# Will this change to a Trainium2 kernel pass its check?

The kernel runs 3 model parts in a row (loftr, citri, dsdec) on the 8 cores of one Trainium2 chip. It is written with Tile and Bass and kept as a source tree under src/, which a build step joins into one file. The check builds it, runs it in the instruction-level simulator with the race detector on, and compares the outputs with a reference. The source before the change passes.

## The change

~~~diff
--- a/src/citri/pair.py
+++ b/src/citri/pair.py
@@ -3,12 +3,12 @@
 HALF = 16
 def norm(k):
     with solo(k, "pair", k.a.h3[:], k.a.h3p[:]):
-        exchange.to_partner(k, k.pair.credit, k.mark.h3, 1, k.a.h3p[:], k.a.h3[:], k.pair.h3)
+        exchange.to_partner(k, ((k.mark.h3, 1),), k.a.h3p[:], k.a.h3[:], k.pair.h3, k.pair.credit)
         k.nc.gpsimd.nop().then_inc(k.mark.pair, 1)
     k.tc.no_sync_barrier()
 def parts(k, n):
     with solo(k, "parts", k.a.psend[:], k.a.precv[:]):
-        exchange.to_partner(k, None, k.act, n.act, k.a.precv[:], k.a.psend[:], k.pair.parts)
+        exchange.to_partner(k, ((k.pair.credit, HALF), (k.act, n.act)), k.a.precv[:], k.a.psend[:], k.pair.parts)
         k.nc.gpsimd.nop().then_inc(k.mark.parts, 1)
     k.tc.no_sync_barrier()
 
--- a/src/common/exchange.py
+++ b/src/common/exchange.py
@@ -7,14 +7,14 @@
             cc.wait_inc(recv, inc, acquire=[dst])
         return cc.last_trigger
 GATHER = dict(repeat="R p f -> S p R f")
-def to_partner(k, credit, ready, count, dst, src, there):
+def to_partner(k, ready, dst, src, there, credit=None):
     pool = k.nc.gpsimd
     for arm in pool.switch_core_id(n=CHIP_ARMS):
         other = target(arm, arm.logical % 8 ^ 1)
         assert engines(arm, arm.logical % 8 ^ 1) == 16
+        for sem, value in ready:
+            pool.wait_ge(sem, value)
+        pool.remote_dma(dst, src, remote_sem=there, local_sem=k.sent.pair, **other)
         if credit:
             pool.remote_sem_update(remote_sem=credit, local_sem=k.sent.pair, **other)
-            pool.wait_ge(credit, 16)
-        pool.wait_ge(ready, count)
-        pool.remote_dma(dst, src, remote_sem=there, local_sem=k.sent.pair, **other)
 
--- a/src/schedule.py
+++ b/src/schedule.py
@@ -28,7 +28,6 @@
         n = kv.activate(k, n, 0, p.pe)
         n = p = kv.project(k, n, 1, h)
         n = kv.activate(k, n, 1, p.pe)
-        consts.warm(k, 5, 26)
         n = kv.state(k, n, k.mark.state)
         n = query.project(k, n)
         n = load2.taps(k, n)
@@ -36,7 +35,7 @@
         n = load.columns(k, n)
         n = consts.means(k, n)
         n = state.blank(k, n)
-        consts.warm(k, 3, 44)
+        consts.warm(k, 3, 24)
         close(k, n, "state")
     return n
 def second(k, n):
~~~

## Review

No result has been printed yet; the change moves the credit handshake in exchange.to_partner and drops or shortens consts.warm. Which lines of src/ name pair, credit, parts, to_partner or warm?

~~~text
$ grep -rnE 'credit|to_partner|pair\.|warm\(|precv|psend|h3p|sent\.pair' src
src/citri/down.py:17:        nc.scalar.copy(a.psend[:, o, :], out).then_inc(k.act, 1)
src/citri/down.py:24:    nc.vector.wait_ge(k.pair.parts, HALF)
src/citri/down.py:28:        nc.vector.scalar_tensor_tensor(a.yT[:, o, :], a.f32(o)[:, 0:128], bias, a.precv[:, o, :], OP.add, OP.add, accum_out=a.ysum[:, o:o + 1]).then_inc(k.dve, 1)
src/citri/norm.py:11:    consts.warm(k, 2, 8)
src/citri/norm.py:15:    consts.warm(k, 6, 24)
src/citri/norm.py:20:    consts.warm(k, 6, 18)
src/citri/plan.py:7:    "ident gb2 h3p hidp psend wup wdown wgate wupg wuk wukT lat0 lat1 lat2 latT "
src/citri/plan.py:10:    "ones5 ident y0o vc2 hid2 precv wdown yT ysum ysb wsq lat3 lat4 lat5 latT "
src/citri/up.py:9:    x, hid, width = (a.h3, a.hid2, 129) if own else (a.h3p, a.hidp, 128)
src/citri/up.py:11:        nc.tensor.wait_ge(k.pair.h3, HALF)
src/citri/pair.py:5:    with solo(k, "pair", k.a.h3[:], k.a.h3p[:]):
src/citri/pair.py:6:        exchange.to_partner(k, k.pair.credit, k.mark.h3, 1, k.a.h3p[:], k.a.h3[:], k.pair.h3)
src/citri/pair.py:10:    with solo(k, "parts", k.a.psend[:], k.a.precv[:]):
src/citri/pair.py:11:        exchange.to_partner(k, None, k.act, n.act, k.a.precv[:], k.a.psend[:], k.pair.parts)
src/schedule.py:23:        consts.warm(k, 3, 60)
src/schedule.py:31:        consts.warm(k, 5, 26)
src/schedule.py:39:        consts.warm(k, 3, 44)
src/schedule.py:78:    pair.norm(k)
src/schedule.py:91:    pair.parts(k, n)
src/schedule.py:100:        consts.warm(k, 7, 16)
src/schedule.py:110:        consts.warm(k, 0, 22)
src/schedule.py:150:        consts.warm(k, 3, 24)
src/schedule.py:172:        consts.warm(k, 3, 32)
src/schedule.py:181:        consts.warm(k, 6, 24)
src/schedule.py:191:        k.nc.gpsimd.wait_ge(k.sent.pair, 48)
src/schedule.py:192:        consts.warm(k, 1, 30)
src/common/arena.py:28:    ("ub", [128, 8, 128], BF), ("c2", [128, 8, 128], BF), ("c2q", [128, 8, 128], BF), ("mu2", [128, 128], F32), ("rs3", [128, 128], F32), ("h3", [128, 8, 129], BF), ("gb2", [128, 8], F32), ("h3p", [128, 8, 129], BF),
src/common/arena.py:29:    ("hid2", [128, 8, 128], BF), ("hidp", [128, 8, 128], BF), ("precv", [128, 8, 128], BF), ("yT", [128, 8, 128], BF), ("ysum", [128, 8], F32), ("ysb", [128, 8], BF),
src/common/arena.py:40:PSEND = [("psend", [128, 8, 128], BF)]
src/common/arena.py:69:    put("psend", a, PSEND)
src/common/stream.py:4:    for i, (out, src, credits) in enumerate(loads, first):
src/common/stream.py:7:        for sem, value in credits:
src/common/consts.py:21:def warm(k, bank, count):
src/common/exchange.py:10:def to_partner(k, credit, ready, count, dst, src, there):
src/common/exchange.py:15:        if credit:
src/common/exchange.py:16:            pool.remote_sem_update(remote_sem=credit, local_sem=k.sent.pair, **other)
src/common/exchange.py:17:            pool.wait_ge(credit, 16)
src/common/exchange.py:19:        pool.remote_dma(dst, src, remote_sem=there, local_sem=k.sent.pair, **other)
src/common/kernel.py:23:        self.pair = sems("pair", "credit h3 parts", fresh=True)
src/loftr/norm.py:42:    consts.warm(k, 3, 12)
(44 lines in all)
~~~

The grep showed k.pair.credit in src/citri/pair.py line 6 and the parameter credit in src/common/exchange.py, and the warm calls touched stand at schedule.py lines 31 and 39. In what order does src/schedule.py place these warm calls?

~~~text
$ cat -n src/schedule.py | sed -n '1,60p'
1	from src.citri import conv, down, gate, pair, up
2	from src.citri import load as load2
3	from src.citri import norm as norm2
4	from src.citri import out as out2
5	from src.citri import plan as plan2
6	from src.common import consts, rows, stream
7	from src.common.kernel import START
8	from src.common.sections import close, section, solo
9	from src.dsdec import cache, context, final, latent, scores, vectors, weights
10	from src.dsdec import down as down3
11	from src.dsdec import load as load3
12	from src.dsdec import mlp as mlp3
13	from src.dsdec import oproj as oproj3
14	from src.dsdec import plan as plan3
15	from src.dsdec import query as query3
16	from src.loftr import kv, load, mlp, norm, oproj, out, query, state
17	from src.loftr import plan as plan1
18	def first(k):
19	    with section(k, "state", "01234567", plan1.STATE, ("state", 4, k.a.ssend[:])):
20	        load.start(k)
21	        n = consts.fixed(k, START)
22	        k.nc.tensor.wait_ge(k.dve, 1)
23	        consts.warm(k, 3, 60)
24	        n = h = norm.first(k, n)
25	        n = p = kv.project(k, n, 0, h)
26	        n = h = norm.second(k, n)
27	        n = kv.counts(k, n)
28	        n = kv.activate(k, n, 0, p.pe)
29	        n = p = kv.project(k, n, 1, h)
30	        n = kv.activate(k, n, 1, p.pe)
31	        consts.warm(k, 5, 26)
32	        n = kv.state(k, n, k.mark.state)
33	        n = query.project(k, n)
34	        n = load2.taps(k, n)
35	        n = load2.columns(k, n)
36	        n = load.columns(k, n)
37	        n = consts.means(k, n)
38	        n = state.blank(k, n)
39	        consts.warm(k, 3, 44)
40	        close(k, n, "state")
41	    return n
42	def second(k, n):
43	    a = k.a
44	    with section(k, "dense", "01234567", plan1.DENSE + plan2.DENSE,
45	                 ("h3", 1, a.h3[:]), ("y0r", 1, a.y0r[:])):
46	        stream.behind(k, 1)
47	        n = vectors.columns(k, n)
48	        n = mlp.bias(k, n)
49	        n = norm2.bias(k, n)
50	        n = conv.diagonals(k, n, range(8))
51	        n = state.total(k, n)
52	        n = query.mix(k, n)
53	        n = o = oproj.run(k, n)
54	        n = mlp.norm(k, n)
55	        n = mlp.up(k, n)
56	        n = vectors.turn(k, n)
57	        n = mlp.down(k, n)
58	        stream.run(k, plan1.WMUP, load.weights(k, "w_mup", "w_mdown"))
59	        stream.run(k, plan2.WUP, load2.second(k, o.pe))
60	        n = conv.edges(k, n)
~~~

The grep put pair.norm at schedule.py line 78 and pair.parts at line 91. What stands between those calls?

~~~text
$ cat -n src/schedule.py | sed -n '61,125p'
61	        load3.latent(k)
62	        n = c = conv.run(k, n)
63	        n = r = out.turn(k, n)
64	        n = vectors.blank(k, n)
65	        n = norm2.run(k, n, c.pe)
66	        k.nc.vector.wait_ge(k.dve, n.dve)
67	        k.nc.vector.nop().then_inc(k.mark.h3, 1)
68	        n = up.run(k, n, True)
69	        n = out.copy(k, n, r.pe)
70	        k.nc.vector.wait_ge(k.dve, n.dve)
71	        k.nc.vector.nop().then_inc(k.mark.y0r, 1)
72	        stream.run(k, plan3.WQ, load3.second(k))
73	        close(k, n, "dense")
74	    k.tc.no_sync_barrier()
75	    return n
76	def half(k, n):
77	    a = k.a
78	    pair.norm(k)
79	    with solo(k, "rows0", k.y0[:, :], a.y0r[:]):
80	        rows.send(k, out.places(k, k.y0), k.far.y0, k.sent.y0)
81	        k.nc.gpsimd.nop().then_inc(k.mark.rows0, 1)
82	    k.tc.no_sync_barrier()
83	    with section(k, "pair", "01234567", plan2.PAIR):
84	        n = vectors.pads(k, n)
85	        n = cache.keys(k, n, 4)
86	        n = cache.latents(k, n, 0, ((5, 6, 0), (7, 4, 0), (5, 6, 2)))
87	        n = up.run(k, n, False)
88	        n = down.partial(k, n)
89	        close(k, n, "pair")
90	    k.tc.no_sync_barrier()
91	    pair.parts(k, n)
92	    with solo(k, "y0", k.y0[:, :], k.a.y0r[:]):
93	        rows.keep(k, out.places(k, k.y0), k.own.y0)
94	        rows.landed(k, k.y0, k.far.y0, 3, (k.own.y0, 48), k.mark.y0)
95	    rows.store(k, k.y0, k.outs[0])
96	    with section(k, "down", "01234567", plan2.DOWN, ("gate", 3, a.e2s[:])):
97	        n = down.own(k, n)
98	        n = gate.squeeze(k, n, k.mark.gate)
99	        n = cache.latents(k, n, 3, ((3, 4, 0), (5, 6, 0), (1, 2, 0)))
100	        consts.warm(k, 7, 16)
101	        close(k, n, "down")
102	    return n
103	def third(k, n):
104	    a = k.a
105	    with section(k, "gate", "01234567", plan3.GATE, ("kvs", 1, a.kvs[:]), ("qs", 2, a.qs[:])):
106	        stream.behind(k, 2)
107	        stream.run(k, plan3.WGATE, load3.third(k))
108	        n = gate.excite(k, n)
109	        n = o = out2.own(k, n)
110	        consts.warm(k, 0, 22)
111	        n = gate.forward(k, n)
112	        n = query3.norm(k, n)
113	        n = q = query3.project(k, n, k.mark.kvs)
114	        n = query3.absorb(k, n, k.mark.qs)
115	        for sem, value in ((k.act, q.act), (k.dve, q.dve), (k.mark.qs, 2)):
116	            k.nc.tensor.wait_ge(sem, value)
117	        n = d = out2.rest(k, n)
118	        n = cache.rotary(k, n, (7, 3, 4))
119	        n = out2.turn(k, n, o.pool, d.dve)
120	        close(k, n, "gate")
121	    return n
122	def fourth(k, n):
123	    with section(k, "attend", "01234567", plan3.ATTEND, ("mixs", 1, k.a.mixs[:])):
124	        stream.behind(k, 3)
125	        stream.run(k, plan3.WUV, load3.fourth(k))
~~~

The grep named h3p at src/common/arena.py line 28 and precv at line 29. At which places and over which other tensors does the arena lay h3p, precv and psend?

~~~text
$ cat -n src/common/arena.py | sed -n '1,80p'
1	from src.common.ops import BF, F32
2	BASE, END = 16640, 229344
3	BANKS = 8
4	def lay(base, *items):
5	    out = {}
6	    for name, shape, dtype in items:
7	        size = 4 if dtype == F32 else 2
8	        for n in shape[1:]:
9	            size *= n
10	        out[name] = (base, shape, dtype)
11	        base += -(-size // 32) * 32
12	    return out, base
13	CONST = [
14	    ("ident", [128, 128], BF), ("ones5", [128, 128], BF), ("ones10", [128, 128], BF), ("ones11", [128, 128], BF),
15	    ("e0", [128, 182], BF), ("edge", [128, 4], F32), ("eps", [128, 2], F32), ("brow", [128, 4, 512], BF),
16	    ("vr1", [8, 128], BF), ("vr1b", [20, 128], BF), ("vc1", [128, 28], F32), ("vr2", [88, 128], BF), ("vr2b", [57, 128], BF), ("vc2", [128, 145], F32),
17	    ("vr3", [32, 128], BF), ("vc3", [128, 32], F32), ("turn", [64, 64], BF), ("gc", [6, 512], BF), ("whose", [96, 2, 6], BF), ("cs", [64, 2], F32), ("csb", [64, 2], BF),
18	]
19	ACT1 = [
20	    ("x", [128, 2, 512], BF), ("xh", [128, 2, 512], BF), ("st1", [128, 2, 6], F32), ("mv1", [128, 2, 2], F32), ("rs1", [128, 2], F32),
21	    ("hT", [128, 4, 182], BF), ("neg", [128, 2, 512], F32), ("ek", [128, 2, 512], BF), ("kk", [128, 2, 512], BF), ("vv", [128, 2, 4, 129], BF),
22	    ("ssend", [128, 4, 65], BF), ("sall", [128, 8, 260], BF), ("sn", [128, 4, 128], BF), ("sd", [128, 4, 128], BF),
23	    ("qT", [128, 4, 182], BF), ("mixT", [128, 4, 182], BF), ("x1b", [128, 4, 182], BF), ("c1", [128, 4, 182], BF), ("c1q", [128, 4, 182], BF),
24	    ("mu1", [128, 182], F32), ("rs2", [128, 182], F32), ("h2", [128, 4, 183], BF), ("gb1", [128, 8], F32), ("hid1", [128, 8, 182], BF),
25	]
26	KEEP = [("y0c", [128, 4, 182], BF), ("y0o", [128, 4, 160], BF), ("y0r", [128, 2, 512], BF)]
27	ACT2 = [
28	    ("ub", [128, 8, 128], BF), ("c2", [128, 8, 128], BF), ("c2q", [128, 8, 128], BF), ("mu2", [128, 128], F32), ("rs3", [128, 128], F32), ("h3", [128, 8, 129], BF), ("gb2", [128, 8], F32), ("h3p", [128, 8, 129], BF),
29	    ("hid2", [128, 8, 128], BF), ("hidp", [128, 8, 128], BF), ("precv", [128, 8, 128], BF), ("yT", [128, 8, 128], BF), ("ysum", [128, 8], F32), ("ysb", [128, 8], BF),
30	    ("e2s", [128, 73], BF), ("e2r", [128, 8, 73], BF), ("sq", [128, 4], F32), ("sqb", [128, 1], BF), ("gl", [128, 3, 8], F32),
31	    ("y1T", [128, 8, 128], BF), ("y1r", [128, 1024], BF),
32	]
33	ACT3 = [
34	    ("x3f", [128, 8, 48], F32), ("x3", [128, 8, 48], BF), ("x3q", [128, 8, 48], BF), ("xg", [128, 16, 48], BF), ("r3", [128, 48], F32), ("r3c", [48, 1], F32),
35	    ("qn", [128, 2, 48], BF), ("qr", [64, 2, 48], BF), ("qs", [128, 8, 10, 6], BF), ("qall", [128, 8, 10, 6], BF), ("qpad", [128, 5, 6, 32], BF),
36	    ("kvs", [48, 72], BF), ("kvall", [6, 8, 72], BF), ("latn", [6, 576], BF), ("lsq", [6, 4], F32), ("krt", [64, 6], BF),
37	    ("P", [96, 2, 513], BF), ("smx", [96, 2, 8], F32), ("PT", [128, 2, 4, 96], BF), ("pn", [96, 2, 6], BF), ("PTn", [6, 2, 96], BF), ("ctxT", [128, 4, 96], BF),
38	    ("y2T", [128, 16, 48], BF), *((f"y2r{q}", [48, 512], BF) for q in range(4)), ("rotT", [64, 6, 513], BF),
39	]
40	PSEND = [("psend", [128, 8, 128], BF)]
41	ACT3B = [
42	    ("mixs", [128, 16, 6], BF), ("mixall", [128, 8, 96], BF), ("os", [128, 2, 48], BF), ("oall", [128, 8, 96], BF),
43	    ("xn", [128, 16, 48], F32), ("xnq", [128, 16, 48], BF), ("xg2", [128, 16, 48], BF), ("r4", [128, 48], F32),
44	    ("gt", [128, 3, 48], F32), ("tt", [128, 3, 48], F32), ("ut", [128, 3, 48], F32), ("hid3", [128, 3, 48], BF), ("fs", [128, 96], BF),
45	]
46	W1 = [("wk", [128, 4, 512], BF), ("wv", [128, 4, 512], BF), ("wq", [128, 4, 512], BF), ("wo", [128, 4, 512], BF)]
47	W1B = [("wdown", [128, 8, 1024], BF)]
48	W1C = [("wo3", [128, 16, 256], BF), ("hidall", [128, 8, 144], BF), ("fall", [128, 8, 96], BF)]
49	W2 = [("wmup", [128, 4, 1024], BF), ("wmdown", [128, 8, 512], BF)]
50	W2B = [("wgate", [128, 16, 384], BF)]
51	W3 = [("wup", [128, 8, 1024], BF)]
52	W3B = [(f"wuv{b}", [128, 2048], BF) for b in range(4)]
53	W4 = [("wupg", [128, 16, 384], BF)]
54	DIAG = [("diag", [128, 8, 11, 128], BF)]
55	DIAGB = [("latT", [128, 6, 4, 513], BF)]
56	OWN = [("wq3", [128, 16, 384], BF), ("wsq", [128, 8, 128], BF), ("wex", [128, 1024], BF), *((f"lat{b}", [128, 4, 512], BF) for b in range(6)), ("rot", [128, 6, 4, 64], BF),
57	       ("wkv", [128, 16, 72], BF), ("wuk", [128, 4, 2, 128], BF), ("wukT", [128, 2, 512], BF)]
58	LATE = [("wdown3", [128, 24, 256], BF)]
59	def plan():
60	    spots, marks = {}, {}
61	    def put(mark, base, items, room=None):
62	        got, end = lay(base, *items)
63	        assert room is None or end <= base + room, (mark, end - base, room)
64	        spots.update(got)
65	        marks[mark] = end
66	        return end
67	    a = put("const", BASE, CONST)
68	    b = max(put("act1", a, ACT1), put("act3", a, ACT3))
69	    put("psend", a, PSEND)
70	    c = put("keep", b, KEEP)
71	    d = put("act2", c, ACT2)
72	    put("act3b", c, ACT3B, 12832)
73	    e = put("w1", d, W1)
74	    put("w1b", d, W1B, e - d)
75	    put("w1c", d, W1C, e - d)
76	    f = put("w2", e, W2)
77	    put("w2b", e, W2B, f - e)
78	    h = put("w3", f, W3)
79	    put("w3b", f, W3B, h - f)
80	    f = put("w4", h, W4)
~~~

The grep put warm at src/common/consts.py line 21, and the change drops or shortens two of its calls. What does warm write, into which PSUM bank, and does it move any semaphore count?

~~~text
$ cat -n src/common/consts.py | sed -n '1,60p'
1	import concourse.bass as bass
2	import numpy as np
3	from src.common.ops import AF, OP
4	from src.loftr.config import ROWS
5	from src.common import transposes
6	def fixed(k, n):
7	    nc, a = k.nc, k.a
8	    for t, v in ((a.ones5[:], 1 / 512), (a.brow[:], 0.0), (a.e0[:], 0.0)):
9	        nc.vector.memset(t, v).then_inc(k.dve, 1)
10	    nc.vector.wait_ge(k.dve, n.dve + 3)
11	    for t, v in ((a.e0[0:1, :], 1.0), (a.eps[:, 0:1], 1e-5), (a.eps[:, 1:2], 1e-6)):
12	        nc.vector.memset(t, v).then_inc(k.dve, 1)
13	    nc.gpsimd.memset(a.ident[:], 0.0).then_inc(k.pool, 1)
14	    nc.gpsimd.wait_ge(k.pool, n.pool + 1)
15	    nc.gpsimd.affine_select(out=a.ident[:], in_=a.ident[:], compare_op=OP.not_equal, fill=1.0, base=0, pattern=[[-1, 128]], channel_multiplier=1).then_inc(k.pool, 1)
16	    return n._replace(dve=n.dve + 6, pool=n.pool + 2)
17	def means(k, n):
18	    for t, v in ((k.a.ones10[:], 1 / 1024), (k.a.ones11[:], 1 / 2048)):
19	        k.nc.vector.memset(t, v).then_inc(k.dve, 1)
20	    return n._replace(dve=n.dve + 2)
21	def warm(k, bank, count):
22	    for i in range(count):
23	        k.nc.tensor.matmul(k.a.f32(bank)[:, 0:128], k.a.ones5[:], k.a.ones5[:], start=True, stop=True)
24	def edges(k, engine, pid):
25	    table = np.ones((8, 128, 4), np.float32)
26	    own = np.zeros(256, np.float32)
27	    for first, count, before, after in ROWS:
28	        own[first + before:first + count - after] = 1
29	    table[:, :, 0], table[:, :, 1] = own[:128], own[128:]
30	    table[0, :, 2] = 0
31	    table[7, :, 3] = 0
32	    masks = k.nc.inline_tensor(table, name="masks")
33	    engine.dma_start(out=k.a.edge[:], in_=masks[bass.ds(pid, 1), :, :].rearrange("o p f -> (o p) f")).then_inc(k.small.edge, 16)
34	def rows(engine, sem, tile, vectors):
35	    at = 0
36	    for v in vectors:
37	        flat = v.rearrange("(r c) -> r c", c=128) if len(v.shape) == 1 else v.rearrange("j (b c) -> (j b) c", c=128)
38	        engine.dma_start(out=tile[at:at + flat.shape[0], :], in_=flat).then_inc(sem, 16)
39	        at += flat.shape[0]
40	def turn(k, n, rows, count, bank, out):
41	    nc, a = k.nc, k.a
42	    transposes.turn(k, bank, ((rows[0:count, :], 0),)).then_inc(k.pe, 1)
43	    nc.scalar.wait_ge(k.pe, n.pe + 1)
44	    nc.scalar.activation(out=out, in_=a.bf(bank)[:, 0:count], func=AF.Copy).then_inc(k.act, 1)
45	    return n._replace(pe=n.pe + 1, act=n.act + 1)
~~~

consts.py lines 21 to 23 show that warm writes 128 columns of a PSUM bank with no semaphore step, so the next matter is who uses banks 3 and 5. Which lines of src/loftr name a bank?

~~~text
$ grep -rnE '\.f32\(|\.bf\(|bank' src/loftr
src/loftr/norm.py:30:        src = a.bf(4 * t + half)[:, b % 2 * 128:b % 2 * 128 + m]
src/loftr/query.py:12:            out = a.f32(4 + h)[:, (b % 2) * NP:(b % 2) * NP + NP]
src/loftr/query.py:17:        nc.vector.tensor_scalar(a.neg[:, h, 0:2 * NP], a.f32(4 + h)[:, 0:2 * NP], 0.0, None, OP.min).then_inc(k.dve, 1)
src/loftr/query.py:23:        nc.vector.scalar_tensor_tensor(a.qT[:, 2 * h:2 * h + 2, :].rearrange("p b c -> p (b c)"), a.f32(4 + h)[:, 0:2 * NP], 0.0, ek, OP.max, OP.add).then_inc(k.dve, 1)
src/loftr/query.py:28:        for i, (w, bank) in enumerate(((a.sd, 3), (a.sn, 1))):
src/loftr/query.py:33:                ins = nc.tensor.matmul(a.f32(bank + h)[:, (g % 2) * NP:(g % 2) * NP + NP], w[:, g, :], a.qT[:, g, :], start=True, stop=True)
src/loftr/query.py:37:        nc.scalar.activation(out=den, in_=a.f32(3 + h)[:, 0:2 * NP], func=AF.Ln, bias=a.eps[:, 1:2]).then_inc(k.act, 1)
src/loftr/query.py:42:        nc.vector.tensor_tensor(a.mixT[:, 2 * h:2 * h + 2, :].rearrange("p b c -> p (b c)"), a.f32(1 + h)[:, 0:2 * NP], den, OP.mult).then_inc(k.dve, 1)
src/loftr/kv.py:8:    for i, (w, sem, bank) in enumerate(((a.wk, k.small.keys, KEYS[t]), (a.wv, k.small.values, VALUES[t]))):
src/loftr/kv.py:9:        out = a.f32(bank)[:m, :]
src/loftr/kv.py:21:    p = a.f32(KEYS[t])[:m, :]
src/loftr/kv.py:28:    v = a.f32(VALUES[t])[:m, :].rearrange("p (g c) -> p g c", g=4)
src/loftr/kv.py:41:            out = a.f32(h)[:, (g % 2) * 129:(g % 2) * 129 + 129]
src/loftr/kv.py:44:        p = a.f32(h)[:, 0:258].rearrange("p (g c) -> p g c", g=2)
src/loftr/mlp.py:8:    half = [a.f32(5 + h)[:, 0:2 * NP].rearrange("p (b c) -> p b c", b=2) for h in range(2)]
src/loftr/mlp.py:32:        out = a.f32(1 + o % 4)
src/loftr/mlp.py:48:        out = a.f32(5 + o // 2)[:, at:at + NP]
src/loftr/mlp.py:55:        src = a.f32(5 + o // 2)[:, (o % 2) * NP:(o % 2) * NP + NP]
src/loftr/state.py:12:    out = a.f32(0)[:, 0:260]
src/loftr/out.py:12:        k.nc.vector.tensor_copy(k.a.y0r[:m, t, :], k.a.bf(4 + t)[:m, 0:512]).then_inc(k.dve, 1)
src/loftr/oproj.py:8:        return nc.tensor.matmul(a.f32(5 + b // 2)[:, at + cols.start:at + cols.stop], w, x, start=start, stop=stop, skip_group_check=True)
~~~

Arena lines 68 to 74 lay act2 after keep at b and under w1 at d, so act3b is the placement there that shares bytes with h3p. Which lines touch the act3b tiles?

~~~text
$ grep -rnE 'a\.(mixs|mixall|os|oall|xn|xnq|xg2|r4|gt|tt|ut|hid3|fs|ub|c2|c2q|mu2|rs3|gb2)\b|dma_start_transpose|getattr\(.*a,' src
src/citri/norm.py:9:            copy(a.ub[:, b, c], src).then_inc(sem, 1)
src/citri/norm.py:14:    n = norms.mean(k, n, a.ones10[:], 2, 128, [a.ub[:, b, :] for b in range(8)], a.mu2[:])
src/citri/norm.py:17:    n = norms.center(k, n, [(src, a.c2[:, b, c], a.mu2[:, c], m) for i in range(3) for src, b, c, m in conv.parts(a, i)],
src/citri/norm.py:18:                     [(a.c2[:, s, :], a.c2q[:, s, :], 2 * i + 2) for i, s in enumerate(spans)])
src/citri/norm.py:19:    n = norms.deviation(k, n, a.ones10[:], 3, 128, [(a.c2q[:, b, :], n.act - 2 + b // 3) for b in range(8)], a.eps[:, 1:2], a.rs3[:])
src/citri/norm.py:21:    return norms.scale(k, n, a.c2, a.rs3[:], a.h3, 128, a.vc2[:, VEC["g_a"]:VEC["g_a"] + 8])
src/citri/up.py:21:            nc.vector.tensor_tensor(a.gb2[:, o:o + 1], out[:, 128:129], a.vc2[:, at:at + 1], OP.add).then_inc(k.dve, 1)
src/citri/up.py:24:        nc.scalar.activation(out=hid[:, o, :], in_=out[:, 0:128], func=AF.Gelu_apprx_tanh, bias=a.gb2[:, o:o + 1]).then_inc(k.act, 1)
src/schedule.py:123:    with section(k, "attend", "01234567", plan3.ATTEND, ("mixs", 1, k.a.mixs[:])):
src/schedule.py:170:    with section(k, "project", "34", plan3.PROJECT, ("os", 1, k.a.os[:])):
src/schedule.py:176:    with section(k, "mlp", "2356", plan3.MLP, ("hid3", 1, k.a.hid3[:])):
src/dsdec/down.py:13:    nc.vector.tensor_copy(a.fs[:], a.f32(4)[:, 0:96]).then_inc(k.dve, 1)
src/dsdec/final.py:9:    places = [[(k.a.fall[:, r, :], k.a.fs[:])] for r in range(8)]
src/dsdec/final.py:15:    nc.vector.tensor_tensor(a.y2T[:, 0:2, :], a.fs[:].rearrange("p (i t) -> p i t", i=2), a.xn[:, 0:2, :], OP.add).then_inc(k.dve, 1)
src/dsdec/final.py:19:        nc.vector.tensor_tensor(a.y2T[:, at:end, :], o[:, at:end, :], a.xn[:, at:end, :], OP.add).then_inc(k.dve, 1)
src/dsdec/mlp.py:8:    o = a.oall[:].rearrange("p r (i t) -> p (r i) t", i=2)
src/dsdec/mlp.py:11:        nc.vector.tensor_tensor(a.xn[:, h, :], a.x3[:], o[:, h, :], OP.add).then_inc(k.dve, 1)
src/dsdec/mlp.py:14:        nc.scalar.activation(out=a.xnq[:, h, :], in_=a.xn[:, h, :], func=AF.Square).then_inc(k.act, 1)
src/dsdec/mlp.py:17:        nc.vector.tensor_tensor(a.xg2[:, h, :], a.xn[:, h, :], spread(g, 2, 48), OP.mult).then_inc(k.dve, 1)
src/dsdec/mlp.py:18:    product(k, a.f32(5)[:, 0:48], ((a.ones11[:], a.xnq[:, b, :], *[(k.act, n.act + b // 8 + 1)] * (b % 8 == 0)) for b in range(16))).then_inc(k.pe, 1)
src/dsdec/mlp.py:20:    nc.scalar.activation(out=a.r4[:], in_=a.f32(5)[:, 0:48], func=AF.Ln, bias=a.eps[:, 1:2]).then_inc(k.act, 1)
src/dsdec/mlp.py:22:    nc.scalar.activation(out=a.r4[:], in_=a.r4[:], func=AF.Exp, scale=-0.5).then_inc(k.act, 1)
src/dsdec/mlp.py:30:            ins = product(k, a.f32(bank)[:, o * 48:o * 48 + 48], ((block(w, i, o), a.xg2[:, i, :], *[(k.dve, n.dve - 1 + i // 8)] * (i % 8 == 0)) for i in range(16)))
src/dsdec/mlp.py:33:    for i, (out, bank) in enumerate(((a.gt, 2), (a.ut, 3))):
src/dsdec/mlp.py:35:        nc.vector.tensor_tensor(out[:], a.f32(bank)[:, 0:144].rearrange("p (o t) -> p o t", o=3), spread(a.r4[:], 1, 3), OP.mult).then_inc(k.dve, 1)
src/dsdec/mlp.py:37:    nc.scalar.activation(out=a.tt[:], in_=a.gt[:], func=AF.Tanh, scale=0.5).then_inc(k.act, 1)
src/dsdec/mlp.py:39:    nc.vector.scalar_tensor_tensor(a.tt[:], a.tt[:], 1.0, a.gt[:], OP.add, OP.mult).then_inc(k.dve, 1)
src/dsdec/mlp.py:41:    nc.vector.scalar_tensor_tensor(a.hid3[:], a.tt[:], 0.5, a.ut[:], OP.mult, OP.mult).then_inc(mark, 1)
src/dsdec/mlp.py:44:    return exchange.broadcast(k.tc, (k.a.hidall[:], k.a.hid3[:].rearrange("p o t -> p (o t)"), exchange.GATHER))
src/dsdec/context.py:33:    nc.vector.tensor_copy(a.mixs[:].rearrange("p h b -> p (h b)"), a.f32(2)[:, 0:96]).then_inc(mark, 1)
src/dsdec/oproj.py:5:    return exchange.broadcast(k.tc, (k.a.mixall[:], k.a.mixs[:].rearrange("p h b -> p (h b)"), exchange.GATHER))
src/dsdec/oproj.py:10:        ins = product(k, a.f32(4)[:, i * 48:i * 48 + 48], ((block(a.wo3, h, i), a.mixall[:, :, h * 6:h * 6 + 6]) for h in range(16)))
src/dsdec/oproj.py:13:    nc.vector.tensor_copy(a.os[:].rearrange("p i t -> p (i t)"), a.f32(4)[:, 0:96]).then_inc(mark, 1)
src/dsdec/oproj.py:16:    exchange.broadcast(k.tc, (k.a.oall[:], k.a.os[:].rearrange("p i t -> p (i t)"), exchange.GATHER))
~~~

The bank grep pointed to src/loftr/state.py for bank 0. Does state.total read the broadcast of all eight cores?

~~~text
$ cat -n src/loftr/state.py | sed -n '1,40p'
1	from src.common import exchange
2	from src.common.ops import AF
3	from src.common.gemm import product
4	def blank(k, n):
5	    k.nc.gpsimd.memset(k.a.sn[:], 0.0).then_inc(k.pool, 1)
6	    k.nc.gpsimd.memset(k.a.sd[:], 0.0).then_inc(k.pool, 1)
7	    return n._replace(pool=n.pool + 2)
8	def gather(k):
9	    exchange.broadcast(k.tc, (k.a.sall[:], k.a.ssend[:].rearrange("p g c -> p (g c)"), exchange.GATHER))
10	def total(k, n):
11	    nc, a = k.nc, k.a
12	    out = a.f32(0)[:, 0:260]
13	    product(k, out, ((a.ident[:], a.sall[:, r, :]) for r in range(8))).then_inc(k.pe, 1)
14	    p = out.rearrange("p (g c) -> p g c", g=4)
15	    nc.scalar.wait_ge(k.pe, n.pe + 1)
16	    nc.vector.wait_ge(k.pe, n.pe + 1)
17	    nc.scalar.activation(out=a.sd[0:64, :, 0:64], in_=p[0:64, :, 64:65].broadcast_to([64, 4, 64]), func=AF.Copy).then_inc(k.act, 1)
18	    nc.vector.tensor_copy(a.sd[64:128, :, 64:128], p[64:128, :, 0:1].broadcast_to([64, 4, 64])).then_inc(k.dve, 1)
19	    nc.scalar.activation(out=a.sn[0:64, :, 0:64], in_=p[0:64, :, 0:64], func=AF.Copy).then_inc(k.act, 1)
20	    nc.vector.tensor_copy(a.sn[64:128, :, 64:128], p[64:128, :, 1:65]).then_inc(k.dve, 1)
21	    return n._replace(pe=n.pe + 1, act=n.act + 2, dve=n.dve + 2)
~~~

The first grep showed src/citri/up.py line 11 waiting on k.pair.h3 for HALF before h3p is read. Does that wait precede each read of h3p, and which engine reads it?

~~~text
$ cat -n src/citri/up.py | sed -n '1,35p'
1	from src.citri.config import VEC
2	from src.citri.pair import HALF
3	from src.citri.plan import WUP
4	from src.common import stream
5	from src.common.gemm import block, product
6	from src.common.ops import AF, OP
7	def run(k, n, own):
8	    nc, a = k.nc, k.a
9	    x, hid, width = (a.h3, a.hid2, 129) if own else (a.h3p, a.hidp, 128)
10	    if not own:
11	        nc.tensor.wait_ge(k.pair.h3, HALF)
12	    for o in range(8):
13	        out = a.f32(o % 4)
14	        if o >= 4 or not own:
15	            nc.tensor.wait_ge(k.act, n.act + o - 3)
16	        ready = [[(k.dve, n.dve - 7 + i), stream.landed(k, WUP + i // 4)] if own and o == 0 else [] for i in range(8)]
17	        product(k, out[:, 0:width], ((block(a.wup, i, o), x[:, i, 0:width], *ready[i]) for i in range(8))).then_inc(k.pe, 1)
18	        if own:
19	            at = VEC["b_up"] + o
20	            nc.vector.wait_ge(k.pe, n.pe + o + 1)
21	            nc.vector.tensor_tensor(a.gb2[:, o:o + 1], out[:, 128:129], a.vc2[:, at:at + 1], OP.add).then_inc(k.dve, 1)
22	            nc.scalar.wait_ge(k.dve, n.dve + o + 1)
23	        nc.scalar.wait_ge(k.pe, n.pe + o + 1)
24	        nc.scalar.activation(out=hid[:, o, :], in_=out[:, 0:128], func=AF.Gelu_apprx_tanh, bias=a.gb2[:, o:o + 1]).then_inc(k.act, 1)
25	    return n._replace(pe=n.pe + 8, act=n.act + 8, dve=n.dve + (8 if own else 0))
~~~

The first grep showed src/citri/down.py line 17 writing psend, line 24 waiting on k.pair.parts and line 28 reading precv. Do the count n.act and that wait cover each access with the credit moved?

~~~text
$ cat -n src/citri/down.py | sed -n '1,45p'
1	from src.citri.config import VEC
2	from src.citri.pair import HALF
3	from src.citri.plan import WDOWN
4	from src.common import stream
5	from src.common.gemm import block, product
6	from src.common.ops import OP
7	def partial(k, n):
8	    nc, a = k.nc, k.a
9	    nc.tensor.wait_ge(k.dve, n.dve)
10	    stream.wait(nc.tensor, k, WDOWN)
11	    for o in range(8):
12	        out = a.f32(4 + o % 4)[:, 0:128]
13	        if o >= 4:
14	            nc.tensor.wait_ge(k.act, n.act + o - 3)
15	        product(k, out, ((block(a.wdown, i, o), a.hidp[:, i, :], *[(k.act, n.act - 7 + i)] * (o == 0)) for i in range(8))).then_inc(k.pe, 1)
16	        nc.scalar.wait_ge(k.pe, n.pe + o + 1)
17	        nc.scalar.copy(a.psend[:, o, :], out).then_inc(k.act, 1)
18	    return n._replace(pe=n.pe + 8, act=n.act + 8)
19	def own(k, n):
20	    nc, a = k.nc, k.a
21	    for o in range(8):
22	        out = a.f32(o)[:, 0:128]
23	        product(k, out, ((block(a.wdown, i, o), a.hid2[:, i, :]) for i in range(8))).then_inc(k.pe, 1)
24	    nc.vector.wait_ge(k.pair.parts, HALF)
25	    for o in range(8):
26	        nc.vector.wait_ge(k.pe, n.pe + o + 1)
27	        bias = a.vc2[:, VEC["b_down"] + o:VEC["b_down"] + o + 1]
28	        nc.vector.scalar_tensor_tensor(a.yT[:, o, :], a.f32(o)[:, 0:128], bias, a.precv[:, o, :], OP.add, OP.add, accum_out=a.ysum[:, o:o + 1]).then_inc(k.dve, 1)
29	    return n._replace(pe=n.pe + 8, dve=n.dve + 8)
~~~

The schedule read put rows.send between pair.norm and pair.parts, at line 80 in the block rows0. What does src/common/rows.py wait for and send on GpSimd, and could it block the credit or the parts?

~~~text
$ cat -n src/common/rows.py | sed -n '1,40p'
1	from concourse import mybir
2	from src.common.cores import CHIP_ARMS, arrivals, engines, target
3	def send(k, places, far, sent, ready=()):
4	    to_rank0(k, places, ready, far, sent)
5	def keep(k, places, own):
6	    for dst, src in places[0]:
7	        k.nc.sync.dma_start(out=dst, in_=src).then_inc(own, 16)
8	def to_rank0(k, places, ready, far, sent, ends=()):
9	    pool = k.nc.gpsimd
10	    for arm in pool.switch_core_id(n=CHIP_ARMS):
11	        rank = arm.logical % 8
12	        if rank:
13	            for sem, value in ready:
14	                pool.wait_ge(sem, value)
15	            for dst, src in places[rank]:
16	                pool.remote_dma(dst, src, remote_sem=far, local_sem=sent, **target(arm, 0))
17	            pool.nop().then_inc(far, arrivals(len(places[rank])))
18	            for sem, count in ends:
19	                pool.wait_ge(sem, engines(arm) * count)
20	def landed(k, every, far, count, own, mark):
21	    sp = k.nc.sync
22	    sp.clobber_nop([sp.lower_ap(every[:, :])])
23	    for sem, value in ((far, arrivals(count)), own):
24	        sp.wait_ge(sem, value)
25	    sp.nop().then_inc(mark, 1)
26	def store(k, every, out, send=None):
27	    store = k.nc.sync.dma_start(out=out[:, :], in_=every[:, :], cond=k.nc.sync.partition_id() == 0, max_dma_last_dim=512)
28	    if send:
29	        order = mybir.DependencyInfo(mybir.DependencyClass.Sync, mybir.DependencyReason.DATA)
30	        k.tc.add_manual_dep(store.ins, send.ins.name, order, reason="behind the send")
31	    k.tc.no_sync_barrier()
~~~

The grep showed act3b tiles written in src/dsdec files; state.total reads sall. Where is gather called, between first and second, in which order are the stages run, and what stands at the end of the schedule around the wait for 48 on k.sent.pair at line 191?

~~~text
$ cat -n src/schedule.py | sed -n '148,200p'
148	        n = context.context(k, n)
149	        n = context.mix(k, n, k.mark.mixs)
150	        consts.warm(k, 3, 24)
151	        close(k, n, "attend")
152	    return n
153	def run(k):
154	    n = first(k)
155	    state.gather(k)
156	    stream.release(k)
157	    n = second(k, n)
158	    n = half(k, n)
159	    gate.gather(k)
160	    stream.release(k)
161	    n = third(k, n)
162	    query3.scatter(k)
163	    stream.release(k)
164	    with solo(k, "rows1", k.y1[:, :], k.a.y1r[:]):
165	        rows.send(k, out2.places(k, k.y1), k.far.y1, k.sent.y1)
166	        k.nc.gpsimd.nop().then_inc(k.mark.rows1, 1)
167	    k.tc.no_sync_barrier()
168	    n = fourth(k, n)
169	    oproj3.gather_mix(k)
170	    with section(k, "project", "34", plan3.PROJECT, ("os", 1, k.a.os[:])):
171	        n = oproj3.oproj(k, n, k.mark.os)
172	        consts.warm(k, 3, 32)
173	        close(k, n, "project")
174	    oproj3.gather_o(k)
175	    stream.release(k)
176	    with section(k, "mlp", "2356", plan3.MLP, ("hid3", 1, k.a.hid3[:])):
177	        stream.behind(k, 4)
178	        stream.run(k, plan3.WDOWN, load3.sixth(k))
179	        n = mlp3.norm(k, n)
180	        n = mlp3.gate(k, n, k.mark.hid3)
181	        consts.warm(k, 6, 24)
182	        close(k, n, "mlp")
183	    with solo(k, "y1", k.y1[:, :], k.a.y1r[:]):
184	        rows.keep(k, out2.places(k, k.y1), k.own.y1)
185	        rows.landed(k, k.y1, k.far.y1, 2, (k.own.y1, 32), k.mark.y1)
186	    sent = mlp3.gather_hidden(k)
187	    rows.store(k, k.y1, k.outs[1], sent)
188	    with section(k, "final", "01234", plan3.FINAL, *((f"out{q}", 1, k.a.y2r[q][:]) for q in range(4))):
189	        n = d = down3.down(k, n)
190	        final.send(k, d)
191	        k.nc.gpsimd.wait_ge(k.sent.pair, 48)
192	        consts.warm(k, 1, 30)
193	        n = final.total(k, n)
194	        close(k, n, "final")
195	    for q in range(4):
196	        (k.nc.sync if q % 2 else k.nc.scalar).dma_start(out=k.outs[2][:, q * 512:q * 512 + 512], in_=k.a.y2r[q][:])
~~~

The read showed GpSimd waiting on k.sent.pair for 48 at schedule.py line 191, after the parts, and the gather at line 155 before second. The open matter is how the check judges the changed kernel: does it pass with the remote h3p write no longer behind a credit?

## Verdict

1. The change sends h3 once the own k.mark.h3 is set, then the credit; pair.parts now waits for the credit. One warm call is removed and one is shortened.
2. Data race on h3p, the weightiest risk. Before, the partner's credit preceded the write. Now the own h3 does, which follows state.gather (schedule.py 155) with the partner, through sall in state.total. arena.py 68 to 73 puts h3p above act1, act3 and keep and below w1; act3b shares its bytes, and the printed writers are in src/dsdec, in later stages. up.py 11 waits before h3p is read. Nothing earlier on those bytes was found.
3. precv: arena.py 29 puts it behind h3p, hid2 and hidp, beyond the 12832 bytes allowed to act3b; down.py 24 waits before line 28 reads it. The credit still precedes its write.
4. Semaphores: credit has one sender, the partner, one update and one wait for HALF. The three sends still precede the wait for 48 at line 191.
5. Deadlock: each credit stands behind the wait for the own h3 and before pair.parts; rows.send gets no ready list at line 80. No cycle.
6. warm steps no semaphore (consts.py 21 to 23). kv.py and query.py write the columns they read from banks 0, 1, 3, 4 and 5.
7. Open: the libraries' check on signals was not opened; a refusal is unlikely. Likely passes.

Forecast: passes.

## The check

~~~text
tile_stack_loftr_citri_dsdec.py: 49 modules, 1559 lines
Relative error of output 0 in the simulator: 2.718e-03
Relative error of output 1 in the simulator: 3.253e-03
Relative error of output 2 in the simulator: 4.538e-03
1 passed
~~~

## What the pass rests on

The check passed with three relative errors below 0.005. The credit no longer precedes the h3p write, so the bytes of h3p in ACT2 become the point to test. Which steps of src/citri/norm.py write and read ub and c2 before h3 is complete?

~~~text
$ cat -n src/citri/norm.py | sed -n '1,22p'
1	from src.citri import conv
2	from src.citri.config import VEC
3	from src.common import consts, norms
4	def run(k, n, pe):
5	    nc, a = k.nc, k.a
6	    for i, (engine, copy, sem) in enumerate(((nc.scalar, nc.scalar.copy, k.act), (nc.vector, nc.vector.tensor_copy, k.dve), (nc.scalar, nc.scalar.copy, k.act))):
7	        engine.wait_ge(k.pe, pe - 2 + i)
8	        for src, b, c, m in conv.parts(a, i):
9	            copy(a.ub[:, b, c], src).then_inc(sem, 1)
10	    n = n._replace(act=n.act + 4, dve=n.dve + 2)
11	    consts.warm(k, 2, 8)
12	    nc.tensor.wait_ge(k.act, n.act)
13	    nc.tensor.wait_ge(k.dve, n.dve)
14	    n = norms.mean(k, n, a.ones10[:], 2, 128, [a.ub[:, b, :] for b in range(8)], a.mu2[:])
15	    consts.warm(k, 6, 24)
16	    spans = (slice(0, 3), slice(3, 6), slice(6, 8))
17	    n = norms.center(k, n, [(src, a.c2[:, b, c], a.mu2[:, c], m) for i in range(3) for src, b, c, m in conv.parts(a, i)],
18	                     [(a.c2[:, s, :], a.c2q[:, s, :], 2 * i + 2) for i, s in enumerate(spans)])
19	    n = norms.deviation(k, n, a.ones10[:], 3, 128, [(a.c2q[:, b, :], n.act - 2 + b // 3) for b in range(8)], a.eps[:, 1:2], a.rs3[:])
20	    consts.warm(k, 6, 18)
21	    return norms.scale(k, n, a.c2, a.rs3[:], a.h3, 128, a.vc2[:, VEC["g_a"]:VEC["g_a"] + 8])
22	def bias(k, n):
~~~

The arena keeps ub at c, the first entry of ACT2, and h3p further up. Which lines of src/ use ub at all, in code or in a section's list of names?

~~~text
$ grep -rnE '\bub\b|\bc2\b' src
src/citri/norm.py:9:            copy(a.ub[:, b, c], src).then_inc(sem, 1)
src/citri/norm.py:14:    n = norms.mean(k, n, a.ones10[:], 2, 128, [a.ub[:, b, :] for b in range(8)], a.mu2[:])
src/citri/norm.py:17:    n = norms.center(k, n, [(src, a.c2[:, b, c], a.mu2[:, c], m) for i in range(3) for src, b, c, m in conv.parts(a, i)],
src/citri/norm.py:18:                     [(a.c2[:, s, :], a.c2q[:, s, :], 2 * i + 2) for i, s in enumerate(spans)])
src/citri/norm.py:21:    return norms.scale(k, n, a.c2, a.rs3[:], a.h3, 128, a.vc2[:, VEC["g_a"]:VEC["g_a"] + 8])
src/citri/plan.py:3:    "ones10 vc2 diag wup wdown wsq wex vr3 vc3 csb cs turn ub mu2 c2 c2q rs3 gb2 hid2 wq3 wkv wuk lat0 lat1 lat2 lat3 lat4 lat5 rot qs "
src/common/arena.py:28:    ("ub", [128, 8, 128], BF), ("c2", [128, 8, 128], BF), ("c2q", [128, 8, 128], BF), ("mu2", [128, 128], F32), ("rs3", [128, 128], F32), ("h3", [128, 8, 129], BF), ("gb2", [128, 8], F32), ("h3p", [128, 8, 129], BF),
~~~

The norm read showed ub written at line 9 and read at line 14, and c2 read at line 21; beside these two lines the grep showed ub in its definition at src/common/arena.py line 28 and in the list of names at src/citri/plan.py line 3. The patch puts h3p at base c, over ub and the start of c2. Does the race detector then report the partner's write?

With the credit sent after the h3 data, no credit ahead of the write tells the sender that the bytes of h3p are free. The change is safe since no other tensor of ACT2 lies on the bytes of h3p, and the tiles of act3b that share them are written in later stages. Placed at c, h3p covers ub (2048 bytes) and 16 bytes of c2, which the partner writes and reads in src/citri/norm.py lines 9, 14, 17 and 21. The sender waits for its own h3 alone, and the last common gather ahead of the send is at schedule.py line 155, before these accesses, so the remote write should race with them.

~~~diff
--- a/src/common/arena.py
+++ b/src/common/arena.py
@@ -70,6 +70,7 @@
     c = put("keep", b, KEEP)
     d = put("act2", c, ACT2)
     put("act3b", c, ACT3B, 12832)
+    put("h3p", c, [("h3p", [128, 8, 129], BF)])
     e = put("w1", d, W1)
     put("w1b", d, W1B, e - d)
     put("w1c", d, W1C, e - d)
~~~

The build should succeed and the run should stop with a RaceCondition: the remote DMA write into h3p against the partner's accesses to ub or c2 in src/citri/norm.py, with nothing that orders the two cores.

~~~text
tile_stack_loftr_citri_dsdec.py: 49 modules, 1560 lines
E   concourse.bass_interp.WorkerRaceCondition: Worker process crashed during simulation: 1 (exit code 1), 2 (exit code 1), 4 (exit code 1), 5 (exit code 1), 7 (exit code 1)
E   Worker 1 raised bass_rust.RaceCondition: Multi-core race on timed_kernel/h3p_178: prior op issued by core 0, current op issued by core 1 (detected on core 0)
E   WRITE(timed_kernel/h3p_178) without proper synchronization with prior op READ(timed_kernel/ub_171) which is core 0 PE instruction #430, but this WRITE is only synchronized with core 0 PE instructions through #123.
E   Prior Instruction I-1056 :  PE Matmult wait:S[at_dve]>=64 out=[dt.float32@bank2_set:[[512, 128], [1, 128]]] in=[dt.bfloat16@timed_kernel/ub_171_set:[[1024, 128], [1, 128]], dt.bfloat16@timed_kernel/ones10_96_set:[[128, 128], [1, 128]]] start_tensor_calc=True stop_tensor_calc=False tile_size=(128, 128) tile_position=(0, 0)  layer=timed_kernel
E   Current Instruction I-1337 :  PL RemoteDMAHostgenTriggerAnt wait:S[mark_h3]>=1 out=[dt.bfloat16@timed_kernel/h3p_178_set:[[1032, 128], [1, 1032]]] in=[dt.bfloat16@timed_kernel/h3_176_set:[[1032, 128], [1, 1032]]] local_sem_update=SyncUpdate(sync_type='semaphore', id=160, ant_name='sent_pair', update_mode='sem-add-imm', update_value=16, update_reg=None) dma_engine_masks=[65535] alu_ops=[0] n_srcs=[1] n_dsts=[1] dst_core_ids=[4] dst_routing_ids=[0] dst_write_sems=[164] dst_write_sem_names=['pair_h3'] src_core_ids=[256] src_read_sems=[256] src_read_sem_names=['']  layer=timed_kernel
E   Prior READ AP: PhysicalAccessPattern(ap=[[1024, 128], [1, 128]], offset=0, dtype=dt.bfloat16, dynamic_ap_info=None, memref='timed_kernel/ub_171', memsetref='timed_kernel/ub_171_set', shape_register=None, bass_ap=None)
E   Current WRITE AP: PhysicalAccessPattern(ap=[[1032, 128], [1, 1032]], offset=0, dtype=dt.bfloat16, dynamic_ap_info=None, memref='timed_kernel/h3p_178', memsetref='timed_kernel/h3p_178_set', shape_register=None, bass_ap=None)
E   Shadow view of prior READ:667
E   Shadow view of current WRITE:958
E   Prior Instruction Traceback:
E     File "test_sim_stack_loftr_citri_dsdec.py", line 1161, in test_tile_stack_loftr_citri_dsdec
E       _rtest()
E     File "test_sim_stack_loftr_citri_dsdec.py", line 867, in test_tile_stack_loftr_citri_dsdec
E       _ret = tile_stack_loftr_citri_dsdec_kernel(tc, ins, outs)
E     File "src/main.py:9, in tile_stack_loftr_citri_dsdec_kernel
E       schedule__run(common_kernel__Kernel(tc, ins, outs))
E     File "src/schedule.py:156, in schedule__run
E       n = schedule__second(k, n)
E     File "src/schedule.py:64, in schedule__second
E       n = citri_norm__run(k, n, c.pe)
E     File "src/citri/norm.py:14, in citri_norm__run
E       n = common_norms__mean(k, n, a.ones10[:], 2, 128, [a.ub[:, b, :] for b in range(8)], a.mu2[:])
E     File "src/common/norms.py:6, in common_norms__mean
E       common_gemm__product(k, out, ((ones, r) for r in rounded)).then_inc(k.pe, 1)
E     File "src/common/gemm.py:6, in common_gemm__product
E       ins = k.nc.tensor.matmul(out, w, x, start=start and i == 0, stop=stop and i == len(pieces) - 1, skip_group_check=shared)
E   Current Instruction Traceback:
E     File "test_sim_stack_loftr_citri_dsdec.py", line 1161, in test_tile_stack_loftr_citri_dsdec
E       _rtest()
E     File "test_sim_stack_loftr_citri_dsdec.py", line 867, in test_tile_stack_loftr_citri_dsdec
E       _ret = tile_stack_loftr_citri_dsdec_kernel(tc, ins, outs)
E     File "src/main.py:9, in tile_stack_loftr_citri_dsdec_kernel
E       schedule__run(common_kernel__Kernel(tc, ins, outs))
E     File "src/schedule.py:157, in schedule__run
E       n = schedule__half(k, n)
E     File "src/schedule.py:77, in schedule__half
E       citri_pair__norm(k)
E     File "src/citri/pair.py:6, in citri_pair__norm
E       common_exchange__to_partner(k, ((k.mark.h3, 1),), k.a.h3p[:], k.a.h3[:], k.pair.h3, k.pair.credit)
E     File "src/common/exchange.py:17, in common_exchange__to_partner
E       pool.remote_dma(dst, src, remote_sem=there, local_sem=k.sent.pair, **other)
E   (The other workers' errors are in this exception's `raised`, and on stderr.)
1 failed
~~~

## Why

In src/common/exchange.py the changed to_partner sends h3 once the sender's own k.mark.h3 is set, with no wait for the partner's credit ahead. It passed with h3p apart from the other ACT2 tiles; act3b shares its bytes, and its printed writers, in src/dsdec, run in later stages. With h3p over ub, the run raised a RaceCondition: core 1's write met core 0's PE read of ub (src/citri/norm.py line 14), instruction #430, while synchronized with core 0's PE only through #123. The runs do not isolate the credit wait before pair.parts, the two warm edits or state.gather, and the overlap was not run with the old credit order. To carry away: with no credit ahead of it, the h3 write held where h3p lay apart from ub and raced where h3p covered it.

Read before the verdict: src/schedule.py:1-60, src/schedule.py:61-125, src/common/arena.py:1-80, src/common/consts.py:1-60, src/loftr/state.py:1-40, src/citri/up.py:1-35, src/citri/down.py:1-45, src/common/rows.py:1-40, src/schedule.py:148-200.
